# Will this change to a Trainium2 kernel pass its check?

The kernel runs 3 model parts in a row (electra, cnx2, lstm) on the 8 cores of one Trainium2 chip. It is written with Tile and Bass and kept as a source tree under src/, which a build step joins into one file. The check builds it, runs it in the instruction-level simulator with the race detector on, and compares the outputs with a reference. The source before the change passes.

## The change

~~~diff
--- a/src/common/stream.py
+++ b/src/common/stream.py
@@ -34,9 +34,9 @@
             while at < len(loads) and (k == len(groups) - 1 or sum(size(out) for _, out, _ in loads[first : at + 1]) <= total):
                 at += 1
             self.groups[key] = (loads[first:at], limit)
-    def advance(self, key):
+    def advance(self, key, after=None):
         self.vectors(self.vectors_later.pop(key, ()))
         loads, limit = self.groups.pop(key, ((), 0))
         if loads:
-            self.load(loads, self.env.tile(key)[:], limit)
+            self.load(loads, self.env.tile(key)[:] if after is None else after, limit)
 
--- a/src/loads.py
+++ b/src/loads.py
@@ -8,7 +8,14 @@
     env.stream.vectors(small + c_load.vector_loads(env))
     env.stream.vectors_later = {"e_got_a": ll["small"]}
     env.stream.load(now)
-    rest = c_load.loads(env, 0) + c_load.loads(env, 1) + ll["in"] + ll["back"] + ll["out"] + ll["up"] + ll["down"]
+    rest = c_load.loads(env, 0) + c_load.loads(env, 1) + ll["in"] + ll["back"]
     sizes = {"e_got_a": 3.1, "c_edges": 0.9, "c_hall_0_2": 0.6, "c_sizes_0": 0.7, "c_got_0_2": 1.4, "c_hall_1_2": 0.9, "c_sizes_1": 0.75}
-    env.stream.plan({key: (mb * 1e6, LIMIT) for key, mb in sizes.items()} | {"l_xin_2": (0, 300_000)}, rest)
+    env.stream.plan({key: (mb * 1e6, LIMIT) for key, mb in sizes.items()} | {"l_xin_2": (0, LIMIT)}, rest)
+    tail = ll["out"] + ll["up"] + ll["down"]
+    counts = {f"state {i}": n for i, n in enumerate((5, 4, 3, 3, 2, 2, 3))}
+    at = 0
+    for key, n in counts.items():
+        env.stream.groups[key] = (tail[at : at + n], LIMIT)
+        at += n
+    assert at == len(tail), (at, len(tail))
 
--- a/src/lstm/chain.py
+++ b/src/lstm/chain.py
@@ -21,6 +21,7 @@
     ps = recur.drive(env, 0)
     for i in range(STEPS):
         recur.step(env, i, ps)
+        env.stream.advance(f"state {i}", env.tile("l_trail")[:, i])
         side.go("unpack", 1)
         if i + 1 < STEPS:
             ps = recur.drive(env, i + 1)
~~~

## Review

The diff takes the out, up and down loads out of the planned list rest and puts them into seven groups that are released by columns of l_trail inside the step loop. Which lines of src/ call advance, plan or load, and which lines write or read l_trail?

~~~text
$ grep -rnE 'stream\.|l_trail|l_xin_2|"state' src
src/electra/chain.py:33:    env.stream.advance("e_got_a")
src/electra/chain.py:51:    env.stream.advance("c_edges")
src/cnx2/chain.py:35:        env.stream.advance(f"c_hall_{b}_2")
src/cnx2/chain.py:43:        env.stream.advance(f"c_sizes_{b}")
src/cnx2/chain.py:47:        env.stream.advance(f"c_got_{b}_2")
src/rounds.py:7:THIRD_ROUND = ["l_xin_0", "l_xin_1", "l_xin_2", "l_trail", *(f"l_{t}_{i}" for i in range(len(CHUNKS)) for t in ("all_stats", "hin", "hall"))]
src/lstm/recur.py:7:    out = env.tile("l_trail")[:, i].rearrange("p q b s -> p q (b s)")
src/lstm/recur.py:8:    env.exchange.gather(out, env.tile("l_hT")[:, i % 2, :], "R (q u) c -> S (R u) q c", sizes={"u": 16}, key=f"state {i}")
src/lstm/recur.py:21:    nc, trail, back = env.nc, env.tile("l_trail"), env.tile("l_back")
src/lstm/recur.py:26:            env.exchange.read_early(mm, f"state {i}")
src/lstm/chain.py:19:    env.stream.advance("l_xin_2")
src/lstm/project.py:16:            nc.tensor.matmul(out, lhsT=env.tile("l_trail")[:, i + 1, q, b, :], rhs=env.tile("l_wo")[:, kt, :], start=False, stop=kt == KT - 1)
src/lstm/plan.py:24:    "l_trail": ([128, STEPS + 1, 8, 2, SEQ], BF16, "c_fold_1", "l_tail"),
src/loads.py:8:    env.stream.vectors(small + c_load.vector_loads(env))
src/loads.py:9:    env.stream.vectors_later = {"e_got_a": ll["small"]}
src/loads.py:10:    env.stream.load(now)
src/loads.py:13:    env.stream.plan({key: (mb * 1e6, LIMIT) for key, mb in sizes.items()} | {"l_xin_2": (0, 300_000)}, rest)
~~~

The grep printed the advance calls, the gather of each step into l_trail in src/lstm/recur.py:7-8, and l_trail's span from c_fold_1 to l_tail in src/lstm/plan.py:24. How does src/lstm/chain.py order the steps, the side work and the advance at line 19?

~~~text
$ cat -n src/lstm/chain.py | sed -n '1,50p'
1	from src.cnx2 import emit
2	from src.common.env import ACT
3	from src.common.warm import warm
4	from src.electra import emit as e_emit
5	from src.electra.config import SECOND
6	from src.lstm import project, recur, tail
7	from src.lstm.config import CHUNKS, STEPS
8	EMITS = ("cnx2 emit", "electra emit a", "electra emit b")
9	def run(env):
10	    side, projection = env.side, project.Projection(env)
11	    side.finish("electra b")
12	    env.nc.scalar.preload_act_table(ACT.Sigmoid)
13	    side.finish("lstm prepare")
14	    side.add("cnx2 emit", emit.emit(env))
15	    side.add("electra emit b", e_emit.emit(env, SECOND))
16	    side.add("unpack", emit.unpack(env))
17	    warm(env, 4)
18	    side.go("unpack")
19	    env.stream.advance("l_xin_2")
20	    names = [f"tail {c}" for c in range(len(CHUNKS))]
21	    ps = recur.drive(env, 0)
22	    for i in range(STEPS):
23	        recur.step(env, i, ps)
24	        side.go("unpack", 1)
25	        if i + 1 < STEPS:
26	            ps = recur.drive(env, i + 1)
27	        if i > 0:
28	            projection.step(i - 1)
29	            for c, (first, steps) in enumerate(CHUNKS):
30	                if first + steps == i:
31	                    side.add(names[c], tail.tail(env, c, projection.ps))
32	        side.share(EMITS, 3 if i < 4 else 1)
33	        warm(env, 1 if any(n in side.stages for n in names) else 6)
34	        for name in names:
35	            side.window(name, 2)
36	    warm(env, 6)
37	    projection.step(STEPS - 1)
38	    side.finish(*EMITS)
39	    side.add(names[-1], tail.tail(env, len(CHUNKS) - 1, projection.ps))
40	    side.race(names[-1])
~~~

The same grep pointed to src/lstm/plan.py:24, where the l_ tiles are declared with what appear to be a first and a last marker. Where do the weight tiles of the tail live, and from which marker?

~~~text
$ cat -n src/lstm/plan.py | sed -n '1,70p'
1	from src.common.env import BF16, F32
2	from src.common.vectors import rows_plan
3	from src.lstm.config import CHUNKS, GATES, HT, KT, MINE, OWN, SEQ, STEPS, WIDE, XK
4	HID = [("lstm_b_mup", 1)]
5	PLAN = rows_plan("l_hid", HID, MINE, "c_load", "l_tail")
6	PLAN |= {
7	    **{f"l_xin_{p}": ([128, 8, 2, 48], BF16, "c_fold_1", "l_recur") for p in range(3)},
8	    "l_x": ([128, XK, 384], BF16, "c_fold_1", "l_recur"),
9	    "l_in": ([128, XK, GATES, OWN], BF16, "c_load", "l_recur"),
10	    "l_in2": ([128, XK, GATES, OWN], BF16, "c_load", "c_fold_1"),
11	    "l_back": ([128, KT, GATES, OWN], BF16, "c_load", "l_recur"),
12	    "l_bin": ([1, GATES, OWN], BF16, "c_load", "l_recur"),
13	    "l_wo": ([128, KT, OWN], BF16, "c_load", "l_tail"),
14	    "l_bo": ([1, OWN], BF16, "c_load", "l_tail"),
15	    "l_up": ([128, KT, MINE], BF16, "c_load", "l_tail"),
16	    "l_down": ([128, 8 * HT, OWN], BF16, "c_load", "l_tail"),
17	    "l_bdown": ([1, OWN], BF16, "c_load", "l_tail"),
18	    "l_g": ([128, OWN], BF16, "c_load", "l_tail"),
19	    "l_b": ([128, OWN], BF16, "c_load", "l_tail"),
20	    "l_c0": ([128, WIDE], BF16, "c_load", "c_fold_1"),
21	    "l_gc": ([128, 2, WIDE], F32, "c_load", "l_recur"),
22	    "l_h": ([128, 64], BF16, "c_load", "l_recur"),
23	    "l_hT": ([128, 2, 64], BF16, "c_load", "l_recur"),
24	    "l_trail": ([128, STEPS + 1, 8, 2, SEQ], BF16, "c_fold_1", "l_tail"),
25	    "l_act": ([128, 3, WIDE], F32, "l_recur", "l_recur"),
26	    "l_tmp": ([128, 3, WIDE], F32, "l_recur", "l_recur"),
27	}
28	for i, (_, steps) in enumerate(CHUNKS):
29	    n = steps * SEQ
30	    PLAN |= {
31	        f"l_res_{i}": ([n, OWN], BF16, "c_fold_1", "l_tail"),
32	        f"l_z_{i}": ([n, OWN], F32, "l_recur", "l_tail"),
33	        f"l_stats_{i}": ([n, 6], F32, "l_recur", "l_tail"),
34	        f"l_all_stats_{i}": ([n, 8, 6], F32, "c_fold_1", "l_tail"),
35	        f"l_small_{i}": ([n, 4], F32, "l_recur", "l_tail"),
36	        f"l_zn_{i}": ([n, OWN], F32, "l_recur", "l_tail"),
37	        f"l_znb_{i}": ([n, OWN], BF16, "l_recur", "l_tail"),
38	        f"l_znT_{i}": ([128, 2, n], BF16, "l_recur", "l_tail"),
39	        f"l_hin_{i}": ([128, KT, n], BF16, "c_fold_1", "l_tail"),
40	        f"l_hid_{i}": ([128, HT, n], BF16, "l_recur", "l_tail"),
41	        f"l_hall_{i}": ([128, 8, HT, n], BF16, "c_fold_1", "l_tail"),
42	        f"l_y_{i}": ([n, OWN], BF16, "l_recur", "l_tail"),
43	    }
44	STAGES = ["l_recur", "l_tail"]
~~~

src/lstm/chain.py:22-28 places projection.step(i - 1) after step i, and plan.py lines 13-19 give the tail weights from c_load to l_tail. In which order, and in how many pieces, does src/lstm/load.py (likely the source of ll in the diff) list out, up and down?

~~~text
$ cat -n src/lstm/load.py | sed -n '1,60p'
1	import concourse.bass as bass
2	from src.common import vectors
3	from src.common.env import ALU
4	from src.lstm.config import BANKS, D, GATES, GROUPS, KT, OWN, SEQ, SLIM, WIDE, XK
5	from src.lstm.plan import HID
6	def mine(env, weight, gate=0):
7	    return weight[:, bass.ds(env.ranks["sync"] * OWN + gate * D, OWN)]
8	def by_unit(name, tile, weight):
9	    rows = weight.rearrange("(r k u) c -> r u k c", r=8, k=KT)
10	    return [(name, tile[SLIM * r : SLIM * (r + 1)], rows[r]) for r in range(8)]
11	def loads(env):
12	    i = {n.removeprefix("lstm_"): v for n, v in env.ins.items() if n.startswith("lstm_")}
13	    t, at = env.tile, bass.ds(env.ranks["gpsimd"] * OWN, OWN)
14	    w_in = []
15	    for g in range(GATES):
16	        for name, lo in (("l_in", 0), ("l_in2", 768)):
17	            w_in.append((name, t(name)[:, :, g, :], mine(env, i["w_in"][lo : lo + 768, :], g).rearrange("(k p) c -> p k c", p=128)))
18	    small = [("l_bin", t("l_bin")[:], i["b_in"][:].rearrange("(g c) -> g c", c=D).unsqueeze(0)[:, :, at])]
19	    for name, source in (("l_h", "h0"), ("l_c0", "c0")):
20	        for j in range(GROUPS):
21	            small.append((name, t(name)[j * SEQ : (j + 1) * SEQ, :WIDE], i[source][:, j * WIDE : (j + 1) * WIDE]))
22	    small += vectors.loads(env, "l_hid", HID)
23	    small += [(a, t(a)[:], i[b][:].unsqueeze(0)) for a, b in (("l_bo", "b_o"), ("l_bdown", "b_mdown"))]
24	    small += [(a, t(a)[:], i[b][:].unsqueeze(0).broadcast_to([128, OWN])) for a, b in (("l_g", "g_m"), ("l_b", "b_m"))]
25	    back = [load for g in range(GATES) for load in by_unit("l_back", t("l_back")[:, :, g, :], mine(env, i["w_back"][:, :], g))]
26	    out = by_unit("l_wo", t("l_wo")[:], i["w_o"][:, :])
27	    up = by_unit("l_up", t("l_up")[:], i["w_mup"][:, :])
28	    wide = i["w_mdown"][:, :].rearrange("(k p) c -> p k c", p=128)
29	    down = [("l_down", t("l_down")[:, k : k + 4], wide[:, k : k + 4]) for k in range(0, 24, 4)]
30	    return {"in": w_in, "small": small, "back": back, "out": out, "up": up, "down": down}
31	def clear_pads(env):
32	    env.nc.gpsimd.memset(env.tile("l_h")[:, WIDE:], 0.0)
33	def prepare(env):
34	    nc = env.nc
35	    vectors.turn(env, "l_hid", BANKS["prepare"])
36	    nc.vector.tensor_copy(env.tile("l_gc")[:, 1], env.tile("l_c0")[:])
37	    yield
38	    for k in range(XK):
39	        nc.vector.tensor_tensor(env.tile("l_in")[:, k], env.tile("l_in")[:, k], env.tile("l_in2")[:, k], ALU.add)
40	        yield
~~~

src/lstm/recur.py:7-8 showed the gather of a step into column i of l_trail. What does step i read and write before the new advance?

~~~text
$ cat -n src/lstm/recur.py | sed -n '1,60p'
1	from src.common.env import ACT, ALU
2	from src.lstm.config import BANKS, GATES, GROUPS, KT, SEQ, WIDE, XK, slot
3	def share_first(env):
4	    env.nc.vector.transpose(env.tile("l_hT")[:, 0, :], env.tile("l_h")[:])
5	    send(env, 0)
6	def send(env, i):
7	    out = env.tile("l_trail")[:, i].rearrange("p q b s -> p q (b s)")
8	    env.exchange.gather(out, env.tile("l_hT")[:, i % 2, :], "R (q u) c -> S (R u) q c", sizes={"u": 16}, key=f"state {i}")
9	def spots(ps):
10	    return [(ps[SEQ * j : SEQ * (j + 1)], slice(WIDE * j, WIDE * (j + 1))) for j in range(GROUPS)]
11	def drive(env, i):
12	    nc, x, w_in, b_in = env.nc, env.tile("l_x"), env.tile("l_in"), env.tile("l_bin")
13	    ps = env.arena.turn(BANKS["gates"], [128, GATES, WIDE], name="gates")
14	    for out, cols in spots(ps):
15	        nc.tensor.matmul(out, lhsT=env.tile("ones")[0:1, :SEQ], rhs=b_in[:, :, cols], start=True, stop=False)
16	    for k in range(XK):
17	        for out, cols in spots(ps):
18	            nc.tensor.matmul(out, lhsT=x[:, k, i * SEQ : (i + 1) * SEQ], rhs=w_in[:, k, :, cols], start=False, stop=False)
19	    return ps
20	def step(env, i, ps):
21	    nc, trail, back = env.nc, env.tile("l_trail"), env.tile("l_back")
22	    for kt in range(KT):
23	        q, b = slot(kt)
24	        for out, cols in spots(ps):
25	            mm = nc.tensor.matmul(out, lhsT=trail[:, i, q, b, :], rhs=back[:, kt, :, cols], start=False, stop=kt == KT - 1)
26	            env.exchange.read_early(mm, f"state {i}")
27	    act, gc, tmp, h, hT = (env.tile(f"l_{n}") for n in ("act", "gc", "tmp", "h", "hT"))
28	    nc.scalar.activation(act[:, 0:2], ps[:, 0:2], ACT.Sigmoid)
29	    nc.scalar.activation(gc[:, 0], ps[:, 2], ACT.Tanh)
30	    nc.scalar.activation(act[:, 2], ps[:, 3], ACT.Sigmoid)
31	    nc.vector.tensor_tensor(tmp[:, 0:2], act[:, 0:2], gc[:], ALU.mult)
32	    nc.vector.tensor_tensor(gc[:, 1], tmp[:, 0], tmp[:, 1], ALU.add)
33	    nc.scalar.activation(tmp[:, 2], gc[:, 1], ACT.Tanh)
34	    nc.vector.tensor_tensor(h[:, :WIDE], act[:, 2], tmp[:, 2], ALU.mult)
35	    nc.vector.transpose(hT[:, (i + 1) % 2, :], h[:])
36	    send(env, i + 1)
~~~

The diff passes a column of l_trail to the stream as the value after. What does the stream do with that value, which engine issues the loads, and what waits stand ahead of them?

~~~text
$ cat -n src/common/stream.py | sed -n '1,60p'
1	RING = 12
2	LIMIT = 4_000_000
3	def size(ap):
4	    n = 2
5	    for d in ap.shape:
6	        n *= d
7	    return n
8	class Stream:
9	    def __init__(self, env):
10	        self.env, self.groups, self.vectors_later = env, {}, {}
11	        self.rings = [[env.tc.alloc_semaphore(f"stream_{k}_{n}") for n in range(RING)] for k in range(2)]
12	        self.turn = 0
13	    def load(self, loads, after=None, limit=LIMIT):
14	        nc, ring = self.env.nc, self.rings[self.turn % 2]
15	        self.turn += 1
16	        if after is not None:
17	            nc.sync.keepalive_nop([nc.sync.lower_ap(after)])
18	        sizes = [size(out) for _, out, _ in loads]
19	        done, over = {}, 0
20	        with self.env.tc.tile_critical(name=f"stream_{self.turn}", done=done):
21	            for n, (name, out, in_) in enumerate(loads):
22	                while over < n and (sum(sizes[over : n + 1]) > limit or n - over >= RING):
23	                    nc.sync.wait_ge(ring[over % RING], 16 * (over // RING + 1))
24	                    over += 1
25	                nc.sync.dma_start(out=out, in_=in_).then_inc(ring[n % RING], 16)
26	                done.setdefault((ring[n % RING], 16 * (n // RING + 1)), []).append(self.env.tile(name)[:])
27	    def vectors(self, loads):
28	        for _, out, in_ in loads:
29	            self.env.nc.gpsimd.dma_start(out=out, in_=in_)
30	    def plan(self, groups, loads):
31	        at = 0
32	        for k, (key, (total, limit)) in enumerate(groups.items()):
33	            first = at
34	            while at < len(loads) and (k == len(groups) - 1 or sum(size(out) for _, out, _ in loads[first : at + 1]) <= total):
35	                at += 1
36	            self.groups[key] = (loads[first:at], limit)
37	    def advance(self, key):
38	        self.vectors(self.vectors_later.pop(key, ()))
39	        loads, limit = self.groups.pop(key, ((), 0))
40	        if loads:
41	            self.load(loads, self.env.tile(key)[:], limit)
~~~

src/lstm/project.py:16 reads column i + 1 of l_trail and l_wo. Which tiles does each projection step read, and is l_wo read whole from the first step on?

~~~text
$ cat -n src/lstm/project.py | sed -n '1,40p'
1	from src.lstm.config import BANKS, CHUNKS, KT, OWN, SEQ, slot
2	def bias_row(env, ps, n, bias):
3	    env.nc.tensor.matmul(ps, lhsT=env.tile("ones")[0:1, :n], rhs=bias, start=True, stop=False)
4	class Projection:
5	    def __init__(self, env):
6	        self.env, self.ps = env, None
7	    def step(self, i):
8	        env, nc = self.env, self.env.nc
9	        first, steps = next(c for c in CHUNKS if c[0] <= i < sum(c))
10	        if i == first:
11	            self.ps = env.arena.turn(BANKS["proj"], [steps * SEQ, OWN], name="proj")
12	        out = self.ps[(i - first) * SEQ : (i - first + 1) * SEQ, :]
13	        bias_row(env, out, SEQ, env.tile("l_bo")[:])
14	        for kt in range(KT):
15	            q, b = slot(kt)
16	            nc.tensor.matmul(out, lhsT=env.tile("l_trail")[:, i + 1, q, b, :], rhs=env.tile("l_wo")[:, kt, :], start=False, stop=kt == KT - 1)
~~~

load.py:9-10 and 26-29 give 8 out, 8 up and 6 down pieces, matching 5+4+3+3+2+2+3 = 22; l_wo is complete after state 1, before projection.step(0). Open: a read of l_up or l_down emitted before its piece, reuse of the two rings, and sync blocked on a column. Where are l_up and l_down read, and what are CHUNKS, STEPS, window and share?

~~~text
$ grep -rnE '"l_up"|"l_down"|"l_wo"|l_\{|^CHUNKS|^STEPS|STEPS,|def (window|share|race|go|finish|add)|tile_critical|\.sync\.|read_early|keepalive_nop' src
src/electra/load.py:14:    nc.sync.dma_start(out=t("e_wqk")[:, :, 64:128], in_=i["w_k"][:, :].rearrange("(k p) c -> p k c", p=128))
src/electra/load.py:17:    nc.sync.dma_start(out=t("e_bqk")[0:64, :], in_=i["b_q"][:].unsqueeze(1))
src/electra/load.py:18:    nc.sync.dma_start(out=t("e_bqk")[64:128, :], in_=i["b_k"][:].unsqueeze(1))
src/electra/load.py:19:    nc.sync.dma_start(out=t("e_bv")[:], in_=i["b_v"][:].unsqueeze(0))
src/cnx2/chain.py:35:        env.stream.advance(f"c_hall_{b}_2")
src/cnx2/window.py:8:def window(env):
src/cnx2/plan.py:32:            f"c_hall_{b}_{p}": ([128, 8, n, OWN], BF16, "start", up),
src/cnx2/conv.py:15:def share(env, b, norm):
src/cnx2/conv.py:21:        env.exchange.gather(env.tile(f"c_hall_{b}_{p}")[:], h[:, at, :], "R p k c -> S p R k c")
src/cnx2/fold.py:11:        env.exchange.read_early(mm, got.tensor.name)
src/cnx2/up.py:15:        h = env.tile(f"c_hall_{b}_{p}")
src/cnx2/up.py:19:                env.exchange.read_early(mm, h.tensor.name)
src/schedule.py:33:        env.ranks = {"sync": nc.sync.partition_id(), "vector": nc.vector.partition_id(), "gpsimd": nc.gpsimd.partition_id()}
src/rounds.py:7:THIRD_ROUND = ["l_xin_0", "l_xin_1", "l_xin_2", "l_trail", *(f"l_{t}_{i}" for i in range(len(CHUNKS)) for t in ("all_stats", "hin", "hall"))]
src/common/stream.py:17:            nc.sync.keepalive_nop([nc.sync.lower_ap(after)])
src/common/stream.py:20:        with self.env.tc.tile_critical(name=f"stream_{self.turn}", done=done):
src/common/stream.py:23:                    nc.sync.wait_ge(ring[over % RING], 16 * (over // RING + 1))
src/common/stream.py:25:                nc.sync.dma_start(out=out, in_=in_).then_inc(ring[n % RING], 16)
src/common/weave.py:8:    def add(self, name, stage):
src/common/weave.py:16:    def go(self, name, quanta=1):
src/common/weave.py:21:    def window(self, name, quanta):
src/common/weave.py:25:    def finish(self, *names):
src/common/weave.py:29:    def share(self, names, quanta):
src/common/weave.py:34:    def race(self, first):
src/common/vectors.py:30:def add_through(env, out, w, bias, banks):
src/common/exchange.py:23:    def read_early(self, reader, key):
src/common/exchange.py:43:                nc.sync.dma_start(out=out, in_=landing)
src/common/views.py:2:def windows(ap, count, step, width):
src/common/pipeline.py:49:        with self.env.tc.tile_critical(name=f"{self.name}_{name}", done=done):
src/common/norms.py:33:    def add(self, tiles):
src/lstm/recur.py:3:def share_first(env):
src/lstm/recur.py:26:            env.exchange.read_early(mm, f"state {i}")
src/lstm/recur.py:27:    act, gc, tmp, h, hT = (env.tile(f"l_{n}") for n in ("act", "gc", "tmp", "h", "hT"))
src/lstm/norm.py:6:    return lambda name: env.tile(f"l_{name}_{i}")
src/lstm/norm.py:7:def share_statistics(env, i):
src/lstm/config.py:1:D, GATES, SEQ, STEPS, OWN = 1536, 4, 32, 12, 192
src/lstm/config.py:21:CHUNKS = ((0, 4), (4, 4), (8, 3), (11, 1))
src/lstm/mlp.py:11:        nc.tensor.matmul(ps[:], lhsT=env.tile("l_up")[:, kt, m * 128 : (m + 1) * 128], rhs=t("hin")[:, kt, :], start=kt == 0, stop=kt == KT - 1)
src/lstm/mlp.py:13:def share(env, i, m):
src/lstm/mlp.py:25:            nc.tensor.matmul(ps[:], lhsT=t("hall")[:, r, m, :], rhs=env.tile("l_down")[:, HT * r + m, :], start=False, stop=(m, r) == (HT - 1, 7))
(50 lines in all)
~~~

CHUNKS starts with (0, 4) and STEPS is 12, so tail 0 is added at i = 4, with l_up complete (5+4+3+3+2 = 17 pieces, past 16) and l_down holding 1 of 6. How many yields does the tail pass before it reads l_down?

~~~text
$ cat -n src/lstm/tail.py | sed -n '1,40p'
1	from src.common.env import ALU
2	from src.common.weave import AWAY
3	from src.lstm import mlp
4	from src.lstm.config import CHUNKS, HT, OWN, SEQ
5	from src.lstm.norm import normalize, share_statistics, tiles
6	def tail(env, i, ps):
7	    nc, t, (first, steps) = env.nc, tiles(env, i), CHUNKS[i]
8	    rows = slice(first * SEQ, (first + steps) * SEQ)
9	    nc.vector.tensor_tensor(t("z")[:], ps[:], t("res")[:], ALU.add)
10	    share_statistics(env, i)
11	    yield AWAY
12	    normalize(env, i)
13	    yield AWAY
14	    for m in range(HT):
15	        mlp.up(env, i, m)
16	        mlp.share(env, i, m)
17	        yield
18	    for ys in mlp.down(env, i):
19	        if ys is None:
20	            yield
21	    nc.vector.tensor_tensor(t("y")[:], ys[:], t("z")[:], ALU.add)
22	    every = env.dram["y2"]
23	    env.exchange.collect(every[rows, :], lambda r: every[rows, r * OWN : (r + 1) * OWN], t("y")[:], env.outs[2][rows, :])
~~~

The grep pointed to src/lstm/mlp.py:11 and 25 for l_up and l_down. Within which generators and between which yields do these two matmuls stand?

~~~text
$ cat -n src/lstm/mlp.py | sed -n '1,40p'
1	from src.common.env import ACT
2	from src.common.vectors import column
3	from src.lstm.config import BANKS, CHUNKS, HT, KT, OWN, SEQ
4	from src.lstm.norm import tiles
5	from src.lstm.plan import HID
6	from src.lstm.project import bias_row
7	def up(env, i, m):
8	    nc, t, n = env.nc, tiles(env, i), CHUNKS[i][1] * SEQ
9	    ps = env.arena.turn(BANKS["up"], [128, n], name="lup")
10	    for kt in range(KT):
11	        nc.tensor.matmul(ps[:], lhsT=env.tile("l_up")[:, kt, m * 128 : (m + 1) * 128], rhs=t("hin")[:, kt, :], start=kt == 0, stop=kt == KT - 1)
12	    nc.scalar.activation(t("hid")[:, m, :], ps[:], ACT.Relu, bias=column(env, "l_hid", HID, "lstm_b_mup")[:, m : m + 1])
13	def share(env, i, m):
14	    t, n = tiles(env, i), CHUNKS[i][1] * SEQ
15	    if n > 32:
16	        env.exchange.gather(t("hall")[:, :, m, :], t("hid")[:, m, :], "R p n -> S p R n")
17	    elif m == HT - 1:
18	        env.exchange.gather(t("hall")[:], t("hid")[:], "R p m n -> S p R m n")
19	def down(env, i):
20	    nc, t, n = env.nc, tiles(env, i), CHUNKS[i][1] * SEQ
21	    ps = env.arena.bank(BANKS["down"][i], [n, OWN], name="ldown")
22	    bias_row(env, ps[:], n, env.tile("l_bdown")[:])
23	    for m in range(HT):
24	        for r in range(8):
25	            nc.tensor.matmul(ps[:], lhsT=t("hall")[:, r, m, :], rhs=env.tile("l_down")[:, HT * r + m, :], start=False, stop=(m, r) == (HT - 1, 7))
26	        if m < HT - 1:
27	            yield None
28	    yield ps
~~~

The grep pointed to src/common/weave.py:8-34 for add, go, window, share and race. How many quanta does side.window(name, 2) run in each iteration of chain.py:34-35, and what counts as one quantum?

~~~text
$ cat -n src/common/weave.py | sed -n '1,60p'
1	DONE, AWAY = object(), object()
2	def run_all(stage):
3	    for _ in stage:
4	        pass
5	class Side:
6	    def __init__(self):
7	        self.stages = {}
8	    def add(self, name, stage):
9	        assert name not in self.stages, name
10	        self.stages[name] = stage
11	    def step(self, name):
12	        got = next(self.stages[name], DONE)
13	        if got is DONE:
14	            del self.stages[name]
15	        return got
16	    def go(self, name, quanta=1):
17	        for _ in range(quanta):
18	            if name not in self.stages:
19	                return
20	            self.step(name)
21	    def window(self, name, quanta):
22	        for _ in range(quanta):
23	            if name not in self.stages or self.step(name) in (AWAY, DONE):
24	                return
25	    def finish(self, *names):
26	        for name in names:
27	            while name in self.stages:
28	                self.step(name)
29	    def share(self, names, quanta):
30	        for name in names:
31	            while quanta and name in self.stages:
32	                self.step(name)
33	                quanta -= 1
34	    def race(self, first):
35	        while self.stages:
36	            for name in reversed([*self.stages]):
37	                self.window(name, 9 if name == first else 1)
~~~

The grep pointed to src/common/exchange.py:23 and 43, where a sync DMA from a landing buffer stands. How does gather write l_trail for key state i, and what does read_early guard?

~~~text
$ cat -n src/common/exchange.py | sed -n '1,75p'
1	from contextlib import ExitStack
2	from concourse import mybir
3	from concourse.replica_groups import get_cc_xor_peer_info
4	from src.common.env import CORES, GROUPS
5	class Exchange:
6	    def __init__(self, env):
7	        self.env, self.stack, self.round, self.taken = env, None, None, 0
8	        self.sent = {}
9	    def open(self, sems, landings, stream=None):
10	        self.stack, self.taken = ExitStack(), 0
11	        self.round = self.stack.enter_context(self.env.tc.collective(replica_groups=GROUPS, shared_outs=landings, sems=sems, stream=stream))
12	    def close(self):
13	        assert self.taken <= len(self.round.sems), (self.taken, len(self.round.sems))
14	        self.stack.close()
15	        self.round = None
16	    def send(self, pairs, landing, key=None, **pattern):
17	        sem, total, sent = self.round.sems[self.taken], 0, self.sent.setdefault(key or landing.tensor.name, [])
18	        self.taken += 1
19	        for out, in_ in pairs:
20	            total += self.round.remote_dma_broadcast_einops(out, in_, remote_sem=sem, **pattern)
21	            sent.append(self.round.last_trigger)
22	        self.round.wait_inc(sem, total, acquire=[landing])
23	    def read_early(self, reader, key):
24	        for trigger in self.sent[key]:
25	            self.env.tc.declare_no_dep(reader.ins, trigger.ins, reason="the arrival covers the data of every core")
26	    def gather(self, out, in_, pattern, landing=None, **how):
27	        self.send([(out, in_)], out if landing is None else landing, repeat=pattern, **how)
28	    def scatter(self, out, in_, pattern, landing=None, **how):
29	        self.send([(out, in_)], out if landing is None else landing, rearrange=pattern, **how)
30	    def collect(self, landing, spot, in_, out):
31	        nc, sem = self.env.nc, self.round.sems[self.taken]
32	        self.taken += 1
33	        ways = [[get_cc_xor_peer_info(chip + r, r) for r in range(CORES)] for chip in range(0, 128, CORES)]
34	        counts = {tuple(way.peer_dma_mask.bit_count() for way in chip) for chip in ways}
35	        assert len(counts) == 1, counts
36	        for arm in self.env.tc.SwitchCoreId([mybir.EngineType.Pool, mybir.EngineType.SP], n=128):
37	            rank = arm.logical % CORES
38	            way = ways[arm.logical // CORES][rank]
39	            how = dict(pid=way.peer_pid, routing_id=way.peer_routing_id, dma_engine_mask=way.peer_dma_mask)
40	            self.round.remote_dma(spot(rank), in_, remote_sem=sem, **how)
41	            if rank == 0:
42	                self.round.wait_inc(sem, sum(*counts), acquire=[landing])
43	                nc.sync.dma_start(out=out, in_=landing)
~~~

mlp.py:25 reads l_down after AWAY, AWAY and HT unit yields (tail.py:11-18), and weave.py:21-24 ends a window at AWAY. The first l_down read thus falls in i = 7, after state 6 completes the 22 pieces. exchange.py:16-26 showed the gather and read_early, not how the libraries wait. Open: reuse of ring semaphores in tile_critical. Does the changed kernel pass the check?

## Verdict

1. The change moves the out, up and down loads from the planned list rest to seven groups, issued on sync after steps 0 to 6 behind a nop that reads column i of l_trail.
2. Pieces: load.py:9-10, 26-29 give 8 + 8 + 6 = 22, equal to 5+4+3+3+2+2+3, so the assert holds.
3. Read before load: after state 1, 9 pieces are out, so l_wo (8) precedes projection.step(0) at chain.py:28. Tail 0 is added at i = 4; its window ends at AWAY at i = 4 and 5. l_up is read from i = 6, after all 22 pieces (16 needed), as the advance of state 6 stands ahead of the windows. HT = 3 (8 * HT = 24 slices): i = 6 runs m = 0 and 1, i = 7 runs m = 2 and then down. State 6 has issued all 22 by then. Closed.
4. Memory: plan.py:13-16 keeps l_wo, l_up and l_down from c_load to l_tail, so later writes stay within their spans.
5. Column i: send(i) precedes advance(i) (recur.py:36, chain.py:22-24), and each column is gathered once. The emission order shows no cycle; that sync waits for the arrival is likely, as the library was not read.
6. Limit: l_back has 32 pieces; stream.py:22 waits before a ring slot is reused. Closed within one group.
7. Open, and the heaviest: two rings now serve the seven new groups, with counts restarting at 16, and l_up pieces are unread when their ring returns. Tile likely orders the reuse. Weighed as low.

Forecast: passes.

## The check

~~~text
tile_stack_electra_cnx2_lstm.py: 47 modules, 1440 lines
Relative error of output 0 in the simulator: 2.749e-03
Relative error of output 1 in the simulator: 4.247e-03
Relative error of output 2 in the simulator: 5.148e-03
1 passed
~~~

## What the pass rests on

The changed kernel passed, so no fault arose from the loads after the states. A small margin is that of l_wo: 8 pieces are needed before projection.step(0) and states 0 and 1 issue 9. Which lines of the library treat a read of unwritten or conflicting bytes, at the build or in the simulator?

~~~text
$ grep -rnE '[Uu]ninitialized|potentially conflicting|never written|before (it is|being) written|read before' lib/concourse
(library or docs, not printed)
~~~

The grep pointed to check_uninitialized_reads in lib/concourse/bass_interp_rust.pyi:453-465 and timeline_sim.py:176, a simulator option that is true by default; it showed no line that refuses such a read at the build. This run is to find out: what happens when the eighth l_wo piece is issued after projection.step(0)?

The counts 5 and 4 issue 9 pieces before projection.step(0) in iteration 1, so the 8 l_wo pieces of load.py:26 stand ahead of the matmuls of project.py:16. With 5 and 2, the eighth piece, by_unit's r = 7 and the last partitions of l_wo, is issued only after step 2. The matmuls emitted in iteration 1 then have no write of those partitions to wait for, and should read bytes that are unwritten or another tensor's.

~~~diff
--- a/src/loads.py
+++ b/src/loads.py
@@ -12,7 +12,7 @@
     sizes = {"e_got_a": 3.1, "c_edges": 0.9, "c_hall_0_2": 0.6, "c_sizes_0": 0.7, "c_got_0_2": 1.4, "c_hall_1_2": 0.9, "c_sizes_1": 0.75}
     env.stream.plan({key: (mb * 1e6, LIMIT) for key, mb in sizes.items()} | {"l_xin_2": (0, LIMIT)}, rest)
     tail = ll["out"] + ll["up"] + ll["down"]
-    counts = {f"state {i}": n for i, n in enumerate((5, 4, 3, 3, 2, 2, 3))}
+    counts = {f"state {i}": n for i, n in enumerate((5, 2, 5, 3, 2, 2, 3))}
     at = 0
     for key, n in counts.items():
         env.stream.groups[key] = (tail[at : at + n], LIMIT)
~~~

Bad read: the build likely succeeds and the simulator stops at a projection matmul that reads l_wo, with a message containing "uninitialized" or "potentially conflicting with"; no deadlock text and no race detector name is expected.

~~~text
tile_stack_electra_cnx2_lstm.py: 47 modules, 1440 lines
E   concourse.bass_interp.WorkerFailure: Worker process crashed during simulation: 1 (exit code 1), 2 (exit code 1), 3 (exit code 1), 4 (exit code 1), 5 (exit code 1), 6 (exit code 1), 7 (exit code 1), 8 (exit code 1)
E   Worker 1 raised RuntimeError: Attempt to read data for sbuf tensor l_wo_187 (id: 35) accessed memory that's partially uninitialized [len(self.mem_ids) = 223]
E   caused by RuntimeError: in instruction I-2201: OpDebugInfo(OpDebugInfoData { op_name: None, tensorizer_id: None, filename: Some("tile_stack_electra_cnx2_lstm.py"), lineno: Some(1268), bass_funcname: Some("lstm_project__Projection.step"), kernel_name: Some("test_tile_stack_electra_cnx2_lstm:timed_kernel"), 
E   (The other workers' errors are in this exception's `raised`, and on stderr.)
1 failed
~~~

## Why

In the changed src/loads.py, the counts 5 and 4 issue nine pieces after steps 0 and 1. The eight l_wo pieces of src/lstm/load.py:26 therefore stand before projection.step(0), which src/lstm/chain.py:28-29 emits in iteration 1. With 5 and 2, the eighth piece came only after step 2, and worker 1 stopped in Projection.step with l_wo partially uninitialized, as forecast. The placing of l_up and l_down rests on the yields of src/lstm/tail.py and src/lstm/mlp.py; apart from the pass, no run tests it. Nor do the runs isolate the reuse of the two semaphore rings in src/common/stream.py, which stayed open in the verdict, or the wait on the l_trail columns. In these runs, the kernel held where every l_wo piece was emitted before the first projection matmul, and failed where one piece came later.

Read before the verdict: src/lstm/chain.py:1-50, src/lstm/plan.py:1-70, src/lstm/load.py:1-60, src/lstm/recur.py:1-60, src/common/stream.py:1-60, src/lstm/project.py:1-40, src/lstm/tail.py:1-40, src/lstm/mlp.py:1-40, src/common/weave.py:1-60, src/common/exchange.py:1-75.
